# Will this change to a Trainium2 kernel pass its check?

The kernel runs 3 model parts in a row (pythia1b, helium, granmoe) on the 8 cores of one Trainium2 chip. It is written with Tile and Bass and kept as a source tree under src/, which a build step joins into one file. The check builds it, runs it in the instruction-level simulator with the race detector on, and compares the outputs with a reference. The source before the change passes.

## The change

~~~diff
--- a/src/schedule.py
+++ b/src/schedule.py
@@ -109,7 +109,9 @@
 def layer_two(k):
     h_body.inputs(k)
     exchange.signal(k, "read", k.kept, *k.squared, k.h_in_ready[1, 7])
-    k.stream.feed(g_load.values(k), k.kept, *k.squared, k.h_in_ready[1, 7], sent(k, "rows_b"))
+    values = g_load.values(k)
+    k.stream.feed(values[:3], k.kept, *k.squared, k.h_in_ready[1, 7])
+    k.stream.feed(values[3:], sent(k, "rows_b"))
     h_body.gate_and_up(k)
     exchange.signal(k, "gated", k.gate_up_done)
     prepare.clear_parts(k)
~~~

## Review

The change splits one feed in layer_two into two feeds with different guards. Which files make up src/, and where are they?

~~~text
$ wc -l src/*
    1 src/NAME
  206 src/build.py
   64 src/common/arena.py
   26 src/common/consts.py
   69 src/common/exchange.py
   34 src/common/fold.py
   39 src/common/kit.py
   19 src/common/norms.py
   80 src/common/order.py
   12 src/common/shapes.py
   22 src/common/store.py
   21 src/common/stream.py
   80 src/common/vectors.py
    9 src/common/warm.py
   78 src/granmoe/attend.py
   36 src/granmoe/body.py
   15 src/granmoe/config.py
   22 src/granmoe/finish.py
   17 src/granmoe/load.py
   42 src/granmoe/plan.py
   80 src/granmoe/prepare.py
   59 src/granmoe/project.py
   52 src/helium/body.py
    5 src/helium/config.py
   23 src/helium/down.py
   18 src/helium/finish.py
   44 src/helium/gate_up.py
   17 src/helium/load.py
   31 src/helium/norm.py
   25 src/helium/plan.py
   23 src/main.py
   50 src/pythia1b/attend.py
    8 src/pythia1b/config.py
   54 src/pythia1b/finish.py
   20 src/pythia1b/load.py
   57 src/pythia1b/mlp.py
   29 src/pythia1b/norm.py
   57 src/pythia1b/plan.py
   45 src/pythia1b/project.py
   66 src/pythia1b/prompt.py
    9 src/pythia1b/rope.py
   49 src/pythia1b/second.py
   33 src/pythia1b/spread.py
  136 src/schedule.py
 1882 total
~~~

The listing gave src/common/stream.py 21 lines. What does feed do with its list of loads and with the guards that follow, and on which queue?

~~~text
$ cat -n src/common/stream.py | sed -n '1,21p'
1	from src.common.order import Count
2	SLOTS = 8
3	SHORT = 1024
4	class Stream:
5	    def __init__(self, k):
6	        self.k, self.next = k, 0
7	        self.slots = [Count(k, f"stream_{n}", step=16) for n in range(SLOTS)]
8	    def load(self, queue, name, out, in_, *after, **dma):
9	        k, slot = self.k, self.slots[self.next % SLOTS]
10	        self.next += 1
11	        k.hold(queue, *after)
12	        if slot.value:
13	            k.hold(queue, slot.now())
14	        k.loaded[name] = slot.mark(queue.dma_start(out=out, in_=in_, **dma))
15	    def marks(self, name):
16	        return [mark for part, mark in self.k.loaded.items() if part.rstrip("0123456789") == name]
17	    def feed(self, loads, *after, **dma):
18	        for name, out, in_ in loads:
19	            self.load(self.k.sp, name, out, in_, *after, **dma)
20	    def feed_beside_sends(self, loads, *after):
21	        self.feed(loads, *after, max_dma_last_dim=SHORT)
~~~

Stream.feed passes all guards to k.hold on the SP queue before each load (stream.py lines 8 to 19), so after the change the first three values loads lose sent rows_b. What do layer_one's rest, layer_two and its followers in src/schedule.py place around this?

~~~text
$ cat -n src/schedule.py | sed -n '80,136p'
80	    vectors.load_small(k)
81	    k.stream.feed(load.projections(k) + load.up(k) + load.out(k))
82	    k.stream.feed(g_load.projections(k))
83	    prompt.projections(k, prompt.front(k))
84	    k.stream.feed(h_load.gate(k) + h_load.up_low(k), k.k_filled)
85	    prompt.attention_and_up(k)
86	    k.hold(k.pool, k.softmax_done)
87	    project.clear(k)
88	    second.up_first_half(k)
89	    k.stream.feed(h_load.up_high(k), k.up_done)
90	    vectors.load_own(k)
91	    k.stream.feed(g_load.keys(k))
92	    second.down_second_half(k)
93	    k.folded_b = [second.gather_half_b(k, lane) for lane in range(2)][-1]
94	    second.down_early(k, range(0, 12, 2))
95	    second.turn_keys(k)
96	    prepare.repeat_keys(k)
97	    second.down_early(k, range(12, 16, 2))
98	    second.turn_half_b(k, second.RESIDUAL_BANK)
99	    halves = [row_transfer(k.a["piece_b"][:, n, :], k.a["rows_b"][:, n]) for n in range(2)]
100	    second.send_early(k)
101	    exchange.to_root(k, [exchange.Job("rows_b", halves, (*k.pieces_b, arrival(k, "part_early")))])
102	    h_down = h_load.down(k)
103	    k.stream.feed_beside_sends(h_down[:3], arrival(k, "y1"))
104	    k.stream.feed(h_down[3:] + g_load.output(k), sent(k, "part_early"))
105	    project.keep_residual(k)
106	    prepare.load_library(k)
107	    h_body.squares(k, 0)
108	    h_body.squares(k, 1)
109	def layer_two(k):
110	    h_body.inputs(k)
111	    exchange.signal(k, "read", k.kept, *k.squared, k.h_in_ready[1, 7])
112	    k.stream.feed(g_load.values(k), k.kept, *k.squared, k.h_in_ready[1, 7], sent(k, "rows_b"))
113	    h_body.gate_and_up(k)
114	    exchange.signal(k, "gated", k.gate_up_done)
115	    prepare.clear_parts(k)
116	    h_body.down_first(k)
117	    exchange.gather(k, "x", k.a["send_x"], k.a["recv_x"], k.shared, arrival(k, "read"))
118	def end_of_layer_two(k):
119	    take(h_body.down_lane(k, 0))
120	    h_body.send_lane(k, 0)
121	    h_body.early_rows(k)
122	    early = exchange.Job("rows_early", [row_transfer(k.a["piece_early"], k.a["rows_early"])], (k.piece_early, arrival(k, "gated")))
123	    exchange.to_root(k, [early])
124	def layer_three(k):
125	    lane_1 = h_body.down_lane(k, 1)
126	    take(lane_1, 2)
127	    g_body.decode(k, lane_1)
128	    second.send_late(k, k.late_parts, arrival(k, "gated"))
129	    exchange.to_root(k, [from_first_columns(k, f"rows_h{n}", k.pieces_h[n]) for n in range(2)])
130	    exchange.scatter(k, "part_z", k.a["g_part"].rearrange("p (s c) -> p s c", s=CORES), k.a["recv_part"], k.part_z, arrival(k, "x"))
131	    g_finish.sum_parts(k)
132	    g_body.late_rows(k)
133	    z = exchange.Job("z", [(lambda rank: k.a["recv_z"][:, rank, :], k.a["recv_z"][:, 0, :])], (k.z_summed,), from_root=False)
134	    exchange.to_root(k, [z, from_first_columns(k, "rows_late", *k.pieces_late)])
135	def from_first_columns(k, rows, *ready):
136	    return exchange.Job(rows, [row_transfer(k.a[rows][:, :OWN], k.a[rows])], ready, from_root=False)
~~~

schedule.py line 112 guards with sent(k, "rows_b"), and the listing has src/common/exchange.py. What does sent return, and what does it guard?

~~~text
$ cat -n src/common/exchange.py | sed -n '1,69p'
1	from typing import NamedTuple
2	from concourse.libnrt import PhysicalAddress
3	from concourse.replica_groups import get_dma_mask_from_physical, logical_to_physical_core_id
4	from src.common.order import Mark
5	from src.common.shapes import CORES, OWN
6	NODE_CORES, ALL_ENGINES = 128, 16
7	class Port:
8	    def __init__(self, k, name):
9	        self.arrived, self.sent = (k.tc.alloc_semaphore(f"{kind}_{name}") for kind in ("arrived", "sent"))
10	        self.total, self.own = 0, k.pool.remote_dma_broadcast_local_sem_inc
11	def _open(k, name, after):
12	    port = k.ports[name] = Port(k, name)
13	    k.hold(k.pool, *after)
14	    return port
15	def _send(k, name, out, in_, after, **pattern):
16	    port = _open(k, name, after)
17	    inst = k.pool.remote_dma_broadcast_einops(out, in_, port.arrived, port.sent, **pattern)
18	    port.total = inst.ins.remote_sem_inc()
19	class Job(NamedTuple):
20	    name: str
21	    transfers: list
22	    after: tuple
23	    from_root: bool = True
24	def to_root(k, jobs):
25	    ports = [Port(k, job.name) for job in jobs]
26	    for port, job in zip(ports, jobs):
27	        senders = range(0 if job.from_root else 1, CORES)
28	        port.total, port.own = sum(_engines(r) for r in senders) * len(job.transfers), ALL_ENGINES * len(job.transfers)
29	        k.ports[job.name] = port
30	    for arm in k.pool.switch_core_id(n=NODE_CORES):
31	        rank = arm.logical % CORES
32	        root = PhysicalAddress.from_phys(logical_to_physical_core_id(arm.logical - rank))
33	        mask = get_dma_mask_from_physical(arm.pa.phys, root.phys)
34	        assert mask.bit_count() == _engines(rank)
35	        for port, job in zip(ports, jobs):
36	            for mark in job.after:
37	                k.pool.wait_ge(mark.sem, mark.value)
38	            sent = 0
39	            if rank or job.from_root:
40	                for to, source in job.transfers:
41	                    k.pool.remote_dma(to(rank), source, port.arrived, port.sent, root.pnc, root.rid, mask)
42	                    sent += _engines(rank)
43	            if rank:
44	                k.pool.sem_inc(port.arrived, port.total)
45	            if sent < port.own:
46	                k.pool.sem_inc(port.sent, port.own - sent)
47	def all_sent(k):
48	    for name in k.ports:
49	        k.hold(k.pool, sent(k, name))
50	def _engines(rank):
51	    return ALL_ENGINES if rank < CORES // 2 else 8
52	def arrival(k, name):
53	    return Mark(k.ports[name].arrived, k.ports[name].total, None)
54	def sent(k, name):
55	    return Mark(k.ports[name].sent, k.ports[name].own, None)
56	def signal(k, name, *after):
57	    port = _open(k, name, after)
58	    inst = k.pool.remote_sem_update_broadcast(port.arrived, port.sent)
59	    port.total = inst.ins.remote_sem_inc()
60	def scatter(k, name, send, recv, *after):
61	    _send(k, name, recv, send, after, rearrange="R p S t -> S p R t")
62	def lane_of(ap, lane):
63	    return ap.rearrange("p (i j) t -> p j i t", j=2)[:, lane]
64	def both_lanes(ap):
65	    return ap.rearrange("p (i j) t -> p i (j t)", j=2)
66	def gather(k, name, mine, every, *after):
67	    _send(k, name, every, mine, after, repeat="R p f -> S p R f")
68	def row_transfer(piece, rows):
69	    return lambda rank: rows[:, rank * OWN : (rank + 1) * OWN], piece
~~~

schedule.py calls g_load.values(k) in line 112, and the listing has src/granmoe/load.py. How many loads does values return, and which tiles does each write?

~~~text
$ cat -n src/granmoe/load.py | sed -n '1,17p'
1	from src.common.shapes import P
2	from src.granmoe.config import LANES
3	STAGES = (slice(0, 8), slice(8, 14), slice(14, 22), slice(22, 24))
4	def _past(k, name):
5	    return k.ins["granmoe_" + name][:, 0].rearrange("b (p l) e -> p b (l e)", l=LANES)
6	def keys(k):
7	    return [("k_past", k.a["k_past"], _past(k, "k_past"))]
8	def values(k):
9	    return [(f"v_stage{n}", k.a[f"v_stage{n}"], _past(k, "v_past")[:, seqs]) for n, seqs in enumerate(STAGES)]
10	def projections(k):
11	    loads = []
12	    for name, to in (("w_q", "g_wq"), ("w_k", "g_wk"), ("w_v", "g_wv")):
13	        src = k.ins["granmoe_" + name].rearrange("(i p j) c -> p i (j c)", p=P, j=2)
14	        loads.append((to, k.a[to].rearrange("p (i j) c -> p i (j c)", j=2), src))
15	    return loads
16	def output(k):
17	    return [("g_wo", k.a["g_wo"][:, 0, :], k.ins["granmoe_w_o"][:, :])]
~~~

The loads of values go into tiles that likely have addresses in src/granmoe/plan.py. Which bytes do these tiles occupy?

~~~text
$ cat -n src/granmoe/plan.py | sed -n '1,42p'
1	from src.common.arena import BF16, F32
2	from src.common.shapes import P
3	from src.granmoe.config import COLUMNS, HEAD, LANES, NEW, OWN, PADDED, PAIRS, ROWS, SEQS, TILES
4	SMALL = 8192
5	BUFFERS = [
6	    ("k_past", "act", 36864, (ROWS, SEQS, LANES * HEAD), BF16, "front", "down_b"),
7	    ("v_stage0", "w1", 56832, (ROWS, 8, LANES * HEAD), BF16, "singles", "hdown"),
8	    ("v_stage1", "act", 9216, (ROWS, 6, LANES * HEAD), BF16, "singles", "hdown"),
9	    ("v_stage2", "act", 45056, (ROWS, 8, LANES * HEAD), BF16, "singles", "hdown"),
10	    ("v_stage3", "act", 67712, (ROWS, 2, LANES * HEAD), BF16, "singles", "hdown"),
11	    ("v_past", "w1", 44544, (ROWS, LANES, SEQS * HEAD), BF16, "hdown", "decode"),
12	    ("g_wq", "act", 49152, (P, TILES, 2 * HEAD), BF16, "front", "up"),
13	    ("g_wk", "act", 51200, (P, TILES, HEAD), BF16, "front", "up"),
14	    ("g_wv", "act", 52224, (P, TILES, HEAD), BF16, "front", "up"),
15	    ("f_tmp", "act", 53248, (P, 2, TILES * HEAD), F32, "front", "up"),
16	    ("g_wo", "w2", 28672, (P, 2, 1024), BF16, "down_b", "final"),
17	    ("keys_t", "act", 49152, (P, PAIRS, COLUMNS), BF16, "down_b", "decode"),
18	    ("f_q", "act", 57984, (P, TILES, 2, 2 * HEAD), BF16, "front", "decode"),
19	    ("f_k", "act", 62080, (P, TILES, 2 * HEAD), BF16, "front", "decode"),
20	    ("f_v", "act", 64128, (P, TILES, 2 * HEAD), BF16, "front", "decode"),
21	    ("recv_part", "w1", 38400, (P, 8, OWN), BF16, "hdown", "final"),
22	    ("recv_z", "w1", 38912, (P, 8, OWN), F32, "hdown", "final"),
23	    ("g_trig", "const", 3264, (P, 2, 32), BF16, "front", "final"),
24	    ("row_trig", "const", 1472, (1, 2, 32), BF16, "front", "front"),
25	    ("parity", "const", 2816, (P, PAIRS, 2, 2), F32, "front", "final"),
26	    ("pick_new", "const", 3008, (NEW + 1, P), BF16, "front", "final"),
27	    ("g_x", "const", 3392, (P, TILES, PADDED), BF16, "up", "decode"),
28	    ("g_sq", "w1", SMALL + 512, (P, TILES, SEQS), BF16, "hdown", "decode"),
29	    ("g_root", "w1", SMALL + 896, (P, SEQS), F32, "hdown", "decode"),
30	    ("g_mask", "w1", SMALL + 992, (P, PAIRS, 2, 2), F32, "hdown", "decode"),
31	    ("g_q", "w1", SMALL + 1184, (P, PAIRS, 2, 2), BF16, "hdown", "decode"),
32	    ("g_ktmp", "w1", SMALL + 1280, (P, PAIRS, 2), F32, "hdown", "decode"),
33	    ("g_v", "w1", SMALL + 1376, (P, SEQS), F32, "hdown", "decode"),
34	    ("g_top", "w1", SMALL + 1472, (P, 2, 48), F32, "hdown", "decode"),
35	    ("g_diff", "w1", SMALL + 1856, (P, LANES, 48), F32, "hdown", "decode"),
36	    ("g_p", "w1", SMALL + 2624, (P, LANES, 48), BF16, "hdown", "decode"),
37	    ("g_tmp", "w1", SMALL + 3008, (P, 3, 48), F32, "hdown", "decode"),
38	    ("g_mix", "const", 3904, (P, 16, 2, 2), BF16, "up", "decode"),
39	    ("g_part", "w1", SMALL + 3584, (P, 256), BF16, "hdown", "final"),
40	    ("g_rows", "w1", SMALL + 4096, (P, 256), F32, "hdown", "final"),
41	    ("g_out", "w1", SMALL + 5120, (P, 256), BF16, "hdown", "final"),
42	]
~~~

granmoe/load.py line 9 gives four loads, v_stage0 to v_stage3, so the change leaves v_stage3 alone behind sent rows_b. granmoe/plan.py lines 7 to 10 place them in w1 and act from phase singles. Which pythia1b tiles, such as piece_b or rows_b, lie under them?

~~~text
$ cat -n src/pythia1b/plan.py | sed -n '1,57p'
1	from src.common.arena import BF16, F32
2	from src.common.shapes import EARLY, HALF, LATE, OWN, P, T, TILES
3	BUFFERS = [
4	    ("x", "w1", 0, (P, 3, 2048), BF16, "front", "front"),
5	    ("w_v", "w1", 12288, (P, 2, 2048), BF16, "front", "qk"),
6	    ("w_q", "w1", 20480, (P, 2, 2048), BF16, "front", "qk"),
7	    ("w_k", "w1", 28672, (P, 2, 2048), BF16, "front", "qk"),
8	    ("h_a", "w1", 36864, (P, TILES, T), BF16, "front", "qk"),
9	    ("h_m", "w1", 49280, (P, TILES, T), BF16, "front", "up"),
10	    ("w_up", "w2", 0, (P, 2, 8192), BF16, "front", "up"),
11	    ("w_o", "w3", 0, (P, 2, 2048), BF16, "front", "decode"),
12	    ("w_down", "w3", 8192, (P, 8, 2048), BF16, "front", "decode"),
13	    ("hid_b", "act", 0, (P, 8, HALF), BF16, "attend", "down_b"),
14	    ("hid_a", "act", 3072, (P, 8, HALF), BF16, "up", "decode"),
15	    ("q_t", "act", 6144, (P, 2, T), BF16, "qk", "attend"),
16	    ("k_t", "act", 7680, (P, 2, T), BF16, "qk", "attend"),
17	    ("trig_raw", "act", 9216, (32, 2, T // 32, 32), BF16, "front", "qk"),
18	    ("junk", "act", 12288, (P, 2048), BF16, "front", "front"),
19	    ("v_r", "act", 13824, (P, 3, OWN), BF16, "qk", "attend"),
20	    ("probs", "act", 11520, (P, 3, T), BF16, "attend", "attend"),
21	    ("probs_t", "act", 9216, (P, 3, T), BF16, "attend", "attend"),
22	    ("mix_t", "act", 15360, (P, 2, T), BF16, "attend", "decode"),
23	    ("rope_tab", "act", 16896, (64, 2, T), BF16, "front", "attend"),
24	    ("rope_tmp", "act", 18432, (64, 2, T), F32, "attend", "attend"),
25	    ("x_own", "act", 66176, (P, 3, OWN), BF16, "front", "decode"),
26	    ("send_b", "act", 21504, (P, TILES, HALF), BF16, "down_b", "down_a"),
27	    ("recv_b0", "act", 27648, (P, 8, HALF), BF16, "front", "down_a"),
28	    ("recv_b1", "act", 30720, (P, 8, HALF), BF16, "front", "down_a"),
29	    ("recv_y0", "act", 6144, (P, 8, HALF), BF16, "down_b", "gate_up"),
30	    ("recv_y1", "act", 9216, (P, 8, HALF), BF16, "down_b", "gate_up"),
31	    ("send_early", "w1", 56832, (P, TILES, EARLY), BF16, "down_b", "gate_up"),
32	    ("recv_early", "act", 16896, (P, 8, 2 * EARLY), BF16, "down_b", "hdown"),
33	    ("send_late", "w1", 26624, (P, TILES, LATE), BF16, "hdown", "decode"),
34	    ("recv_late", "w1", 42496, (P, 8, 2 * LATE), BF16, "hdown", "decode"),
35	    ("own_b", "const", 4096, (P, 2, HALF), BF16, "down_b", "decode"),
36	    ("own_early", "const", 4864, (P, 2, EARLY), BF16, "hdown", "decode"),
37	    ("fold_tmp", "act", 12288, (P, 2, 2 * EARLY), F32, "down_b", "decode"),
38	    ("piece_b", "act", 67712, (96, 2, OWN), BF16, "down_a", "gate_up"),
39	    ("piece_early", "w1", 37376, (P, OWN), BF16, "hdown", "decode"),
40	    ("rows_b", "act", 36864, (96, 2, 2048), BF16, "down_a", "singles"),
41	    ("rows_early", "w1", 28672, (P, 2048), BF16, "hdown", "final"),
42	    ("rows_late", "w1", 32768, (LATE, 2048), BF16, "hdown", "final"),
43	    ("gains", "const", 0, (P, 88), F32, "front", "final"),
44	    ("rows_8", "const", 4096, (9, 1024), BF16, "front", "front"),
45	    ("rows_1", "const", 352, (4, P), BF16, "front", "front"),
46	    ("rows_2", "act", 68736, (15, OWN), BF16, "front", "decode"),
47	    ("pick_biases", "act", 69248, (3, P), BF16, "front", "decode"),
48	    ("bias", "const", 928, (P, 20), F32, "front", "final"),
49	    ("stats", "const", 1024, (P, 3, 24), F32, "front", "front"),
50	    ("moments", "const", 1312, (P, 3, 2), F32, "front", "front"),
51	    ("norm_scale", "const", 1344, (P, 3), F32, "front", "front"),
52	    ("act_sums", "const", 1376, (P, 4), F32, "front", "front"),
53	    ("row_max", "const", 1408, (P, 3, 2), F32, "front", "down_a"),
54	    ("row_sum", "const", 1440, (P, 3, 2), F32, "front", "down_a"),
55	]
56	GAIN_A, BIAS_A, GAIN_M, BIAS_M, GAIN_H, GAIN_G = 0, 16, 32, 48, 64, 80
57	B_Q, B_K, B_V, B_O, B_DOWN, B_UP, B_OUT = 0, 2, 4, 6, 8, 10, 18
~~~

schedule.py line 99 itself pairs piece_b with rows_b for the transfers, after line 98 calls turn_half_b of src/pythia1b/second.py. What does second.py read and write, and what sets pieces_b?

~~~text
$ cat -n src/pythia1b/second.py | sed -n '1,49p'
1	from src.common import exchange
2	from src.common.exchange import arrival, both_lanes, lane_of
3	from src.common.fold import to_rows
4	from src.common.shapes import EARLY, HALF
5	from src.granmoe import prepare
6	from src.pythia1b import finish, mlp
7	RESIDUAL_BANK = 1
8	KEY_BANKS = (0, 2, 3, 4)
9	EARLY_TOKENS, LATE_TOKENS = slice(0, EARLY), slice(EARLY, HALF)
10	def up_first_half(k):
11	    for f, bank in enumerate((6, 7, 4, 5, 1, 0, 2, 3)):
12	        mlp.gelu(k, f, 0, bank, mlp.up(k, f, 0, bank))
13	    k.up_done = k.now("pe")
14	    for _ in prepare.fold_weights(k):
15	        pass
16	    k.weights_folded = k.now("dve")
17	def down_second_half(k):
18	    for lane in range(2):
19	        for i in range(8):
20	            d = 2 * i + lane
21	            mlp.down_tiles(k, [d], 1, slice(0, HALF), 4 + i % 4, k.a["send_b"][:, d : d + 1, :])
22	        exchange.scatter(k, f"part_b{lane}", lane_of(k.a["send_b"], lane), k.a[f"recv_b{lane}"], k.now("act"))
23	    k.opened_b = finish.residual(k, "b", RESIDUAL_BANK)
24	def turn_keys(k):
25	    transposed = [prepare.transpose_keys(k, group, bank) for group, bank in enumerate(KEY_BANKS)]
26	    k.hold(k.dve, k.weights_folded)
27	    k.hold(k.act, k.weights_folded)
28	    for group, bank in enumerate(KEY_BANKS):
29	        prepare.keep_keys(k, group, bank, transposed[group], ("dve", "act")[group % 2])
30	    k.keys_made = (k.now("dve"), k.now("act"))
31	def gather_half_b(k, lane):
32	    folded = finish.fold_b(k, lane, RESIDUAL_BANK, k.opened_b)
33	    exchange.gather(k, f"y{lane}", k.a["own_b"][:, lane, :], k.a[f"recv_y{lane}"], folded, arrival(k, f"part_b{lane}"))
34	    return folded
35	def turn_half_b(k, bank):
36	    halves = [(slice(96 * n, 96 * n + 96), k.a["piece_b"][:, n, :]) for n in range(2)]
37	    k.pieces_b = to_rows(k, k.a["own_b"], halves, bank, ("act", "act"), k.folded_b)
38	def down_early(k, tiles):
39	    for d in tiles:
40	        mlp.down_tiles(k, [d, d + 1], 0, EARLY_TOKENS, (5, 6, 7, 4)[d // 2 % 4], k.a["send_early"][:, d : d + 2, :])
41	def send_early(k):
42	    exchange.scatter(k, "part_early", both_lanes(k.a["send_early"]), k.a["recv_early"], k.now("act"), arrival(k, "y1"))
43	def down_late(k, banks):
44	    for n, bank in enumerate(banks):
45	        d = 4 * n
46	        yield from mlp.down_steps(k, range(d, d + 4), 0, LATE_TOKENS, bank, k.a["send_late"][:, d : d + 4, :], step=2)
47	def send_late(k, *after):
48	    exchange.scatter(k, "part_late", both_lanes(k.a["send_late"]), k.a["recv_late"], *after)
49	    k.down_done = k.now("pe")
~~~

The mark k.kept is set by project.keep_residual (schedule.py line 105) in src/granmoe/project.py. What does that mark cover?

~~~text
$ cat -n src/granmoe/project.py | sed -n '1,59p'
1	from src.common.exchange import arrival
2	from src.common.kit import ALU
3	from src.common.norms import inverse_root
4	from src.common.shapes import CORES, HALF, P
5	from src.granmoe.config import PAIRS, PAST, SEQS, TILES, WIDTH
6	def by_group(ap):
7	    return ap.rearrange("p g (r a) -> p r a g", a=2)
8	def clear(k):
9	    k.pool.memset(k.a["g_x"], 0.0)
10	    k.cleared = k.settle("pool", k.pool.memset(k.a["g_mix"], 0.0))
11	def keep_residual(k):
12	    k.hold(k.pool, arrival(k, "y0"), arrival(k, "y1"))
13	    for j in range(2):
14	        k.kept = k.done("pool", k.pool.tensor_copy(k.a["y_last"][:, j], k.a[f"recv_y{j}"][:, 0:4, HALF - SEQS :]))
15	def inputs(k, bank):
16	    k.bank(bank)
17	    k.hold(k.pe, k.kept)
18	    out = k.a.f32(bank, P, TILES * SEQS)
19	    for j in range(2):
20	        lane = out.rearrange("p (i j t) -> p j i t", i=4, j=2)[:, j]
21	        k.pe.matmul(lane, k.a["ident"], k.a["y_last"][:, j], start=j == 0, stop=False, skip_group_check=True)
22	    k.hold(k.pe, arrival(k, "x"))
23	    for r in range(CORES):
24	        last = k.pe.matmul(out, k.a["ident"], k.a["recv_x"][:, r, :], start=False, stop=r == CORES - 1, skip_group_check=True)
25	    x = k.a["g_x"][:, :, :SEQS]
26	    k.hold(k.dve, k.done("pe", last), k.cleared)
27	    k.x_ready = k.done("dve", k.dve.tensor_copy(x, out.rearrange("p (d t) -> p d t", t=SEQS)))
28	    k.release(bank, k.x_ready)
29	    k.hold(k.dve, k.x_ready)
30	    return k.done("dve", k.dve.tensor_tensor(k.a["g_sq"], x, x, ALU.mult))
31	def root(k, bank, squared):
32	    k.bank(bank)
33	    k.hold(k.pe, squared)
34	    out = k.a.f32(bank, P, SEQS)
35	    for d in range(TILES):
36	        last = k.pe.matmul(out, k.a["ones"], k.a["g_sq"][:, d, :], start=d == 0, stop=d == TILES - 1)
37	    k.hold(k.act, k.done("pe", last))
38	    rooted = inverse_root(k, k.a["g_root"], out, WIDTH, k.a["eps"])
39	    k.release(bank, rooted)
40	    k.hold(k.dve, rooted)
41	    root = k.a["g_root"].rearrange("p (r a) -> p r a", a=2).unsqueeze(3).broadcast_to([P, PAIRS, 2, 2])
42	    k.settle("dve", k.dve.tensor_tensor(k.a["g_mask"], k.a["parity"], root, ALU.mult))
43	def products(k, bank):
44	    k.bank(bank)
45	    k.hold(k.pe, k.x_ready)
46	    out = k.a.f32(bank, P, 4, SEQS)
47	    for slot, w in enumerate((k.a["f_q"][:, :, 0, :], k.a["f_q"][:, :, 1, :], k.a["f_k"], k.a["f_v"])):
48	        for d in range(TILES):
49	            last = k.pe.matmul(out[:, slot, :], w[:, d, :], k.a["g_x"][:, d, :SEQS], start=d == 0, stop=d == TILES - 1)
50	    return k.done("pe", last)
51	def keep(k, bank, projected):
52	    out, mask = k.a.f32(bank, P, 4, SEQS), k.a["g_mask"]
53	    k.hold(k.dve, projected)
54	    k.q_ready = k.done("dve", k.dve.tensor_tensor(k.a["g_q"], by_group(out[:, 0:2, :]), mask, ALU.mult))
55	    k.hold(k.dve, k.keys_repeated)
56	    key = out[:, 2, :].rearrange("p (r a) -> p r a", a=2)
57	    k.settle("dve", k.dve.tensor_tensor(k.a["g_ktmp"], key, mask[:, :, :, 0], ALU.mult))
58	    k.key_ready = k.done("dve", k.dve.tensor_tensor(k.a["keys_t"][:, :, PAST], k.a["g_ktmp"][:, :, 0], k.a["g_ktmp"][:, :, 1], ALU.add))
59	    k.release(bank, k.done("dve", k.dve.tensor_tensor(k.a["g_v"], out[:, 3, :], k.a["g_root"], ALU.mult)))
~~~

The v_stage tiles are consumed by granmoe code, likely in src/granmoe/prepare.py. Which waits precede their reads?

~~~text
$ cat -n src/granmoe/prepare.py | sed -n '1,80p'
1	from concourse import bass_isa
2	from src.common.consts import diagonal
3	from src.common.kit import ALU
4	from src.common.shapes import P
5	from src.granmoe.config import COLUMNS, HEAD, LANES, NEW, PAST, ROWS, SEQS, TILES
6	from src.granmoe.load import STAGES
7	from src.pythia1b.plan import GAIN_G
8	GROUP = 3
9	def constants(k):
10	    k.settle("pool", k.pool.memset(k.a["pick_biases"], 1.0))
11	    k.pool.memset(k.a["pick_biases"][0:1, :], 0.0)
12	    parity, pick = k.a["parity"], k.a["pick_new"]
13	    k.settle("pool", k.pool.memset(parity, 0.0))
14	    k.settle("pool", k.pool.memset(parity[0:64, :, 0, :], 1.0))
15	    k.settle("pool", k.pool.memset(parity[64:128, :, 1, :], 1.0))
16	    k.settle("pool", k.pool.memset(pick, 0.0))
17	    k.settle("pool", diagonal(k, pick, NEW, 1.0, step=0))
18	def transpose_keys(k, group, bank):
19	    k.bank(bank)
20	    k.hold(k.pe, k.loaded["k_past"])
21	    out = k.a.bf16(bank, P, GROUP, LANES, ROWS)
22	    for g in range(GROUP):
23	        for lane in range(LANES):
24	            for parity in range(2):
25	                b = 2 * (group * GROUP + g) + parity
26	                keys = k.a["k_past"][:, b, HEAD * lane : HEAD * (lane + 1)]
27	                half = out[HEAD * parity : HEAD * (parity + 1), g, lane, :]
28	                last = k.pe.transpose(half, keys, k.a["ident"][:ROWS, :ROWS])
29	    k.keys_read = k.done("pe", last)
30	    return k.keys_read
31	def keep_keys(k, group, bank, transposed, engine):
32	    on, copy = (k.dve, k.dve.tensor_copy) if engine == "dve" else (k.act, k.act.copy)
33	    k.hold(on, transposed)
34	    pairs = k.a["keys_t"][:, group * GROUP : (group + 1) * GROUP, :PAST]
35	    k.release(bank, k.done(engine, copy(pairs, k.a.bf16(bank, P, GROUP, PAST))))
36	def repeat_keys(k):
37	    k.hold(k.pool, *k.keys_made)
38	    k.keys_repeated = k.done("pool", k.pool.tensor_copy(k.a["keys_t"][:, :, PAST:], k.a["keys_t"][:, :, : COLUMNS - PAST]))
39	def load_library(k):
40	    k.settle("pool", k.pool.partition_all_reduce(k.a["row_sum"][:, 0, :], k.a["row_max"][:, 0, :], P, bass_isa.ReduceOp.max))
41	def clear_parts(k):
42	    k.hold(k.pool, k.gate_up_done)
43	    k.parts_cleared = k.settle("pool", k.pool.memset(k.a["recv_z"], 0.0))
44	def sort_values(k):
45	    k.hold(k.dve, k.gate_up_done)
46	    for n, seqs in enumerate(STAGES):
47	        k.hold(k.dve, k.loaded[f"v_stage{n}"])
48	        source = k.a[f"v_stage{n}"].rearrange("p b (l e) -> p l b e", l=LANES)
49	        by_lane = k.a["v_past"].rearrange("p l (b e) -> p l b e", b=SEQS)[:, :, seqs, :]
50	        k.values_made = k.done("dve", k.dve.tensor_copy(by_lane, source))
51	def _turned(k, w, outs):
52	    by_cos, by_sin = (k.a["f_tmp"][:, n, :].rearrange("p (d h e) -> p d h e", d=TILES, h=2) for n in range(2))
53	    k.hold(k.dve, k.now("dve"))
54	    for n, product in enumerate((by_cos, by_sin)):
55	        trig = k.a["g_trig"][:, n, :].unsqueeze(1).unsqueeze(1).broadcast_to([P, TILES, 2, 32])
56	        yield k.done("dve", k.dve.tensor_tensor(product, w.rearrange("p d (h e) -> p d h e", h=2), trig, ALU.mult))
57	    c, s = by_cos, by_sin
58	    k.hold(k.dve, k.now("dve"))
59	    yield k.done("dve", k.dve.tensor_tensor(c[:, :, 0, :], c[:, :, 0, :], s[:, :, 1, :], ALU.subtract))
60	    yield k.done("dve", k.dve.tensor_tensor(c[:, :, 1, :], c[:, :, 1, :], s[:, :, 0, :], ALU.add))
61	    k.hold(k.dve, k.now("dve"))
62	    yield from _gained(k, k.a["f_tmp"][:, 0, :].rearrange("p (d m) -> p d m", d=TILES), outs)
63	def _gained(k, w, outs):
64	    gain = k.a["gains"][:, GAIN_G : GAIN_G + TILES].unsqueeze(2).broadcast_to([P, TILES, HEAD])
65	    for copy, out in enumerate(outs):
66	        yield k.done("dve", k.dve.tensor_tensor(out[:, :, copy * HEAD : (copy + 1) * HEAD], w, gain, ALU.mult))
67	def fold_weights(k):
68	    k.hold(k.dve, k.biases_made, k.loaded["g_wq"])
69	    f_q = [k.a["f_q"][:, :, g, :] for g in range(2)]
70	    for g in range(2):
71	        yield from _turned(k, k.a["g_wq"][:, :, g * HEAD : (g + 1) * HEAD], (f_q[g], f_q[1 - g]))
72	    k.hold(k.dve, k.loaded["g_wk"])
73	    yield from _turned(k, k.a["g_wk"], (k.a["f_k"], k.a["f_k"]))
74	    k.hold(k.dve, k.loaded["g_wv"])
75	    yield from _gained(k, k.a["g_wv"], (k.a["f_v"], k.a["f_v"]))
76	def cross_output(k):
77	    k.hold(k.dve, k.loaded["g_wo"])
78	    for q in range(4):
79	        here, there = slice(32 * q, 32 * q + 32), slice(32 * (q ^ 2), 32 * (q ^ 2) + 32)
80	        k.output_crossed = k.done("dve", k.dve.tensor_copy(k.a["g_wo"][here, 1, :], k.a["g_wo"][there, 0, :]))
~~~

prepare.py shows DVE reading the stages only after loaded marks. Hazards named: v_stage0 over send_early, v_stage1 over recv_y1, v_stage2 over k_past (next to rows_b), v_stage3 over piece_b. Which engines produce squared and h_in_ready in src/helium/norm.py, and do they read recv_y1?

~~~text
$ cat -n src/helium/norm.py | sed -n '1,31p'
1	from src.common.arena import F32
2	from src.common.exchange import arrival
3	from src.common.kit import ACT, ALU
4	from src.common.norms import inverse_root
5	from src.common.shapes import CORES, HALF, P
6	from src.helium.config import WIDTH
7	from src.pythia1b.plan import GAIN_H
8	def scale_input(k, lane):
9	    k.hold(k.dve, arrival(k, f"y{lane}"))
10	    for i in range(CORES):
11	        y, gain = k.a[f"recv_y{lane}"][:, i, :], k.a["gains"][:, GAIN_H + 2 * i + lane : GAIN_H + 2 * i + lane + 1]
12	        k.h_in_ready[lane, i] = k.done("dve", k.dve.tensor_scalar(k.a[f"h_in{lane}"][:, i, :], y, gain, None, ALU.mult))
13	def squares(k, lane, *free):
14	    k.hold(k.act, arrival(k, f"y{lane}"), *free)
15	    k.squared += (k.done("act", k.act.activation(k.a["h_sq"][:, lane], k.a[f"recv_y{lane}"], ACT.Square)),)
16	def add_squares(k):
17	    lane_0, lane_1 = k.a["h_sq"][:, 0], k.a["h_sq"][:, 1]
18	    exact = lane_1.rearrange("p r t -> p (r t)").bitcast(F32).rearrange("p (r t) -> p r t", r=4)
19	    k.hold(k.dve, *k.squared)
20	    k.settle("dve", k.dve.tensor_tensor(lane_0, lane_0, lane_1, ALU.add))
21	    k.settle("dve", k.dve.tensor_tensor(exact, lane_0[:, 0:4], lane_0[:, 4:8], ALU.add))
22	    k.square_sums = k.done("dve", k.dve.tensor_tensor(lane_0[:, 0:2], exact[:, 0:2], exact[:, 2:4], ALU.add))
23	def root(k, bank):
24	    k.bank(bank)
25	    k.hold(k.pe, k.square_sums)
26	    out = k.a.f32(bank, P, HALF)
27	    for r in range(2):
28	        last = k.pe.matmul(out, k.a["ones"], k.a["h_sq"][:, 0, r, :], start=r == 0, stop=r == 1)
29	    k.hold(k.act, k.done("pe", last))
30	    k.root_ready = inverse_root(k, k.a["h_root"], out, WIDTH, k.a["eps"])
31	    k.release(bank, k.root_ready)
~~~

Act (squares), DVE (scale_input) and Pool (keep_residual) read recv_y0 and recv_y1, and the three kept guards mark each. Sizes of the tiles depend on constants that granmoe/plan.py imports. What are ROWS, SEQS, LANES and HEAD in src/granmoe/config.py?

~~~text
$ grep -rnE '^(ROWS|SEQS|LANES|HEAD|HIDDEN|PAST|NEW|COLUMNS|PAIRS|[A-Z, ]+) = ' src/granmoe/config.py
1:SEQS = 24
2:PAIRS = 12
3:PAST = 320
4:LANES = 4
5:ROWS = 80
6:NEW = 80
7:COLUMNS = 368
8:HEAD = 64
9:TURNED = 32
10:TILES = 8
11:WIDTH = 1024
13:RESIDUAL = 0.22
14:PADDED = 32
15:OWN = 32
~~~

SEQS 24, LANES 4 and HEAD 64 give the size of k_past, and v_stage2 lies right after rows_b. Two things stay likely: that a complete count means the source has been read, and that simulated loads beside sends do no harm. Does the changed kernel pass the check?

## Verdict

1. The change lets SP load v_stage0 to v_stage2 without sent rows_b; v_stage3 keeps it.
2. v_stage3 (act 67712) covers piece_b, which rows_b sends. Its wait remains; kept, squared and h_in_ready are waited for earlier on SP (stream.py 17-19). Closed.
3. v_stage0 (w1 56832) covers send_early. SP waits for sent part_early at schedule.py 104, before these loads. Closed, given that the local semaphore means the source was read (likely).
4. v_stage1 (act 9216) covers recv_y1. Its readers are Act squares, DVE scale_input and Pool keep_residual; the first feed keeps all three marks. Closed.
5. v_stage2 (45056) weighs most: rows_b spans 36864 to 36864 + 2*2048*2 = 45056, so they touch without overlap. k_past ends at 36864 + 24*4*64*2 = 49152 and overlaps. Pe reads it; Act waits for the last transpose (prepare.py 33), Pool waits for keys_made (37) and makes kept later. So kept covers keys_read. Closed.
6. Pool also waits for pieces_b and part_early (exchange.py 36-37) before keep_residual, so kept preserves that order; only send completion was lost, which concerns piece_b.
7. Slot order and counts stay (stream.py 9-14), each port has its own semaphores, and SP waits for the same marks as before, with sent rows_b only moved behind v_stage0 to v_stage2: no new cycle or semaphore race. It passes.

Forecast: passes.

## The check

~~~text
tile_stack_pythia1b_helium_granmoe.py: 42 modules, 1721 lines
Relative error of output 0 in the simulator: 4.123e-03
Relative error of output 1 in the simulator: 4.885e-03
Relative error of output 2 in the simulator: 4.939e-03
1 passed
~~~

## What the pass rests on

The changed kernel passed with relative errors up to 4.939e-03, so the answer held. piece_b and v_stage3 both occupy act 67712 to 67712 + 2*256*2 = 68736, and the changed second feed waits for sent rows_b before v_stage3. Without that wait, does the race detector report the load against the remote send that reads piece_b?

The wait of SP on sent rows_b before v_stage3 guards piece_b, which has the same start and size (act 67712, 1024 bytes) and is the source of Pool's remote sends of rows_b. The marks kept, squared and h_in_ready show at most that those sends were issued, since keep_residual follows them on Pool; they do not show that the sends have finished reading. Without the wait, the DMA write of v_stage3 and the reads of piece_b are unordered, and the race detector should raise RaceCondition on those bytes.

~~~diff
--- a/src/schedule.py
+++ b/src/schedule.py
@@ -111,7 +111,7 @@
     exchange.signal(k, "read", k.kept, *k.squared, k.h_in_ready[1, 7])
     values = g_load.values(k)
     k.stream.feed(values[:3], k.kept, *k.squared, k.h_in_ready[1, 7])
-    k.stream.feed(values[3:], sent(k, "rows_b"))
+    k.stream.feed(values[3:])
     h_body.gate_and_up(k)
     exchange.signal(k, "gated", k.gate_up_done)
     prepare.clear_parts(k)
~~~

The build should succeed and the simulator should stop with RaceCondition between the DMA write of v_stage3 on SP's queue and the remote DMA read of piece_b for rows_b.

~~~text
tile_stack_pythia1b_helium_granmoe.py: 42 modules, 1721 lines
E   concourse.bass_interp.WorkerRaceCondition: Worker process crashed during simulation: 2 (exit code 1), 4 (exit code 1), 8 (exit code 1)
E   Worker 2 raised bass_rust.RaceCondition: Single-core race (core 1)
E   WRITE(timed_kernel/v_stage3_2690) without proper synchronization with prior op READ(timed_kernel/piece_b_1663) that updates sent_rows_b to 16, but this WRITE only waited on sent_rows_b >= 0. The prior op reads the source of core 1's remote-DMA group 5: 0 of 1 directions arrived. Both are SDMA packets (numbered per (queue, engine) ring, over the whole run, in the order their producers registered them): prior is packets on hostgen queue block 1 (after this core's REBASE #1) engines 0,1,2,3,4,5,6,7,8,9,10,11,12,13,14,15 (#5 on engine 0); current is packets on HWDGE queue of SP (qSPDynamicHW) engines 0,1,2,3,4,5,6,7,8,9,10,11,12,13,14,15 (#56 on engine 0): different DMA queues, and nothing but a waited semaphore orders packets across queues. Remedy: wait the earlier DMA's semaphore before issuing the later one.
E   Prior Instruction I-1720 :  PL RemoteDMAHostgenTriggerAnt wait:S[arrived_part_early]>=16 out=[dt.bfloat16@timed_kernel/rows_b_1672_set+256:[[4096, 96], [1, 256]]] in=[dt.bfloat16@timed_kernel/piece_b_1663_set:[[512, 96], [1, 256]]] local_sem_update=SyncUpdate(sync_type='semaphore', id=129, ant_name='sent_rows_b', update_mode='sem-add-imm', update_value=16, update_reg=None) dma_engine_masks=[65535] alu_ops=[0] n_srcs=[1] n_dsts=[1] dst_core_ids=[4] dst_routing_ids=[0] dst_write_sems=[128] dst_write_sem_names=['arrived_rows_b'] src_core_ids=[256] src_read_sems=[256] src_read_sem_names=['']  layer=timed_kernel
E   Current Instruction I-2702 :  SP DMACopy wait:S[stream_4]>=96 out=[dt.bfloat16@timed_kernel/v_stage3_2690_set:[[512, 80], [256, 2], [1, 256]]] in=[dt.bfloat16@granmoe_v_past_set+450560:[[256, 80], [20480, 2], [1, 256]]] queue=qSPDynamicHW mode=Copy oob_is_err=True cce_op=AluOpType.bypass single_packet=False ant_dge_precooked=True  update:S[stream_4]+=16 layer=timed_kernel
E   Prior READ AP: PhysicalAccessPattern(ap=[[512, 96], [1, 256]], offset=0, dtype=dt.bfloat16, dynamic_ap_info=None, memref='timed_kernel/piece_b_1663', memsetref='timed_kernel/piece_b_1663_set', shape_register=None, bass_ap=None)
E   Current WRITE AP: PhysicalAccessPattern(ap=[[512, 80], [256, 2], [1, 256]], offset=0, dtype=dt.bfloat16, dynamic_ap_info=None, memref='timed_kernel/v_stage3_2690', memsetref='timed_kernel/v_stage3_2690_set', shape_register=None, bass_ap=None)
E   Shadow view of prior READ:1622
E   Shadow view of current WRITE:1652
E   Prior Instruction Traceback:
E     File "test_sim_stack_pythia1b_helium_granmoe.py", line 1161, in test_tile_stack_pythia1b_helium_granmoe
E       _rtest()
E     File "test_sim_stack_pythia1b_helium_granmoe.py", line 867, in test_tile_stack_pythia1b_helium_granmoe
E       _ret = tile_stack_pythia1b_helium_granmoe_kernel(tc, ins, outs)
E     File "src/main.py:23, in tile_stack_pythia1b_helium_granmoe_kernel
E       schedule__run(k)
E     File "src/schedule.py:19, in schedule__run
E       schedule__layer_one(k)
E     File "src/schedule.py:101, in schedule__layer_one
E       common_exchange__to_root(k, [common_exchange__Job("rows_b", halves, (*k.pieces_b, common_exchange__arrival(k, "part_early")))])
E     File "src/common/exchange.py:41, in common_exchange__to_root
E       k.pool.remote_dma(to(rank), source, port.arrived, port.sent, root.pnc, root.rid, mask)
E   Current Instruction Traceback:
E     File "test_sim_stack_pythia1b_helium_granmoe.py", line 1161, in test_tile_stack_pythia1b_helium_granmoe
E       _rtest()
E     File "test_sim_stack_pythia1b_helium_granmoe.py", line 867, in test_tile_stack_pythia1b_helium_granmoe
E       _ret = tile_stack_pythia1b_helium_granmoe_kernel(tc, ins, outs)
E     File "src/main.py:23, in tile_stack_pythia1b_helium_granmoe_kernel
E       schedule__run(k)
E     File "src/schedule.py:20, in schedule__run
E       schedule__layer_two(k)
E     File "src/schedule.py:114, in schedule__layer_two
E       k.stream.feed(values[3:])
E     File "src/common/stream.py:19, in feed
E       self.load(self.k.sp, name, out, in_, *after, **dma)
E     File "src/common/stream.py:14, in load
E       k.loaded[name] = slot.mark(queue.dma_start(out=out, in_=in_, **dma))
E   caused by RuntimeError: in instruction I-2702: OpDebugInfo(OpDebugInfoData { op_name: None, tensorizer_id: None, filename: Some("tile_stack_pythia1b_helium_granmoe.py"), lineno: Some(163), bass_funcname: Some("common_stream__Stream.load"), kernel_name: Some("test_tile_stack_pythia1b_helium_granmoe:timed_kernel"), 
E   (The other workers' errors are in this exception's `raised`, and on stderr.)
1 failed
~~~

## Why

In src/granmoe/plan.py v_stage3 starts at act 67712, where src/pythia1b/plan.py places piece_b, the source of the remote sends of rows_b. The change still makes SP wait for sent rows_b before v_stage3 and lets v_stage0 to v_stage2, which share no bytes with piece_b, go ahead of that wait; v_stage2 starts at 45056, where rows_b ends. The changed kernel passed. With the wait removed from the second feed as well, worker 2 raised RaceCondition: v_stage3's write on SP's queue against the send's read of piece_b, with sent_rows_b waited only to 0. The runs do not isolate the guards of the other stages.

To carry away: with SP waiting for sent_rows_b ahead of v_stage3's load the kernel passed, and without that wait the load raced with the send's read of piece_b.

Read before the verdict: src/common/stream.py:1-21, src/schedule.py:80-136, src/common/exchange.py:1-69, src/granmoe/load.py:1-17, src/granmoe/plan.py:1-42, src/pythia1b/plan.py:1-57, src/pythia1b/second.py:1-49, src/granmoe/project.py:1-59, src/granmoe/prepare.py:1-80, src/helium/norm.py:1-31.
